# Will this change to a Trainium2 kernel pass its check?

The kernel runs 3 model parts in a row (beit, qwen317, starcoder3) on the 8 cores of one Trainium2 chip. It is written with Tile and Bass and kept as a source tree under src/, which a build step joins into one file. The check builds it, runs it in the instruction-level simulator with the race detector on, and compares the outputs with a reference. The source before the change passes.

## The change

~~~diff
--- /dev/null
+++ b/src/common/gains.py
@@ -0,0 +1,11 @@
+from src.common.types import AF, OP
+def merge(k, w, g, chunks, at, ready):
+    nc, s = k.nc, k.s
+    ready(nc.scalar)
+    ready(nc.vector)
+    for c in range(chunks):
+        b = c + chunks
+        nc.scalar.activation(w[:, b], w[:, b], AF.Copy, scale=g[:, b:b + 1]).then_inc(s.gw, 1)
+        nc.vector.wait_ge(s.gw, at + c + 1)
+        nc.vector.scalar_tensor_tensor(w[:, c], w[:, c], g[:, c:c + 1], w[:, b], op0=OP.mult, op1=OP.add).then_inc(s.gd, 1)
+
--- a/src/common/norm.py
+++ b/src/common/norm.py
@@ -60,15 +60,14 @@
 def rms_finish(k, at, x, g, d, eps, out):
     nc, s, n, q = k.nc, k.s, at.n, at.dve
     _, t, c = x.shape
-    many = out.shape[2] // c
-    xg = block(k.t.nx, t, many * c)
     across(k, n, q, t)
-    twice = x if many == 1 else x.unsqueeze(2).to_broadcast([128, t, many, c])
-    split = (lambda v: v) if many == 1 else (lambda v: v.rearrange("p t (m c) -> p t m c", m=many))
-    nc.vector.tensor_tensor(split(xg), twice, split(long(g, t)), op=OP.mult).then_inc(s.nd, 1)
+    if g is not None:
+        xg = block(k.t.nx, t, c)
+        nc.vector.tensor_tensor(xg, x, long(g, t), op=OP.mult).then_inc(s.nd, 1)
+        x, q = xg, q + 1
     rstd(k, at, n, t, d, eps)
     nc.vector.wait_ge(s.na, at.norm + 1)
-    nc.vector.wait_ge(s.nd, q + 1)
-    nc.vector.tensor_tensor(out, xg, wide(k.t.nrstd[:, :t], many * c), op=OP.mult).then_inc(s.nd, 1)
-    return at._replace(n=n + 1, norm=at.norm + 1, dve=q + 2)
+    nc.vector.wait_ge(s.nd, q)
+    nc.vector.tensor_tensor(out, x, wide(k.t.nrstd[:, :t], c), op=OP.mult).then_inc(s.nd, 1)
+    return at._replace(n=n + 1, norm=at.norm + 1, dve=q + 1)
 
--- a/src/common/sems.py
+++ b/src/common/sems.py
@@ -13,8 +13,8 @@
         bs=one("bs"), bm=one("bm"), br=one("br"), bx=one("bx"),
         sx=one("sx"), sr=one("sr"), sp=one("sp"),
         nd=one("nd"), na=one("na"),
-        ha=one("ha"), hm=one("hm"),
         rd=one("rd"), ra=one("ra"),
+        gw=one("gw"), gd=one("gd"),
         res=one("res"),
         end=many("end", 2),
         got=many("got", EXCHANGES), sent=many("sent", EXCHANGES),
--- a/src/common/types.py
+++ b/src/common/types.py
@@ -8,6 +8,4 @@
     soft: int = 0
     norm: int = 0
     dve: int = 0
-    hid: int = 0
-    xs: int = 0
 
--- a/src/qwen317/plan.py
+++ b/src/qwen317/plan.py
@@ -11,10 +11,11 @@
     *stack(arena.QWEN_W, 0, 4, ("qqkv_w", [128, 16, 512], BF), ("qo_w", [128, 2, 2048], BF)),
     *stack(arena.QWEN_W + 24_576, 0, 5, ("qgu_w", [128, 2, 16, 768], BF), ("qdown_w", [128, 6, 2048], BF)),
     *stack(A + 62_720, 0, 4, ("qcg", [128, 2, 3, 128], F32), ("qsg", [128, 2, 3, 128], F32), ("qcs", [128, 2, 2, 64], BF), ("qg", [128, 2, 128], BF)),
-    *stack(A + 42_752, 3, 5, ("qhall", [128, 256, 16], BF)),
+    *stack(A + 42_752, 3, 4, ("qz", [128, 256, 8], BF)),
+    *stack(A + 42_752, 5, 5, ("qhall", [128, 256, 16], BF)),
     *stack(A + 10_240, 4, 5, ("qgot", [128, 2, 2048], BF), ("qx", [128, 32, 16], F32)),
     *stack(A + 24_576, 4, 5, ("qpart", [128, 2, 2048], BF)),
-    *stack(A + 50_944, 3, 5, ("qhs", [128, 32, 16], BF)),
+    *stack(A + 50_944, 3, 5, ("qhs", [128, 32, 16], BF), ("qzs", [128, 32, 8], BF)),
     *stack(arena.BEIT_W, 4, 4, ("qn", [128, 2, 3, 128], F32), ("qsw", [128, 2, 3, 128], F32), ("qrot", [128, 2, 384], BF), ("qjunk", [128, 2, 3, 128], BF), ("qv", [128, 2, 3, 128], F32), ("qkt", [128, 3, 256], BF),
            ("qval", [128, 2, 128], BF), ("qp", [128, 4, 256], BF), ("qpts", [128, 2, 512], BF), ("qmix", [128, 2, 256], BF)),
     *stack(A, 5, 5, ("qact", [128, 2, 768], F32), ("qhr", [128, 2, 768], BF)),
--- a/src/qwen317/qkv.py
+++ b/src/qwen317/qkv.py
@@ -1,14 +1,13 @@
 from src.common.arena import narrow16, wide
 from src.common.evac import by_act
 from src.common.matmul import accumulate, flip
-from src.common.stream import landed
 from src.common.types import AF, OP
 def product(k, at, m, x):
     nc, s, t, w = k.nc, k.s, k.t, at.w
     nc.tensor.wait_ge(s.got[x], 16)
-    landed(k, nc.tensor, "qwq", "qwk", "qwv")
+    nc.tensor.wait_ge(s.gd, 8)
     nc.tensor.wait_ge(s.fw[w % 2], 2 * (w // 2))
-    accumulate(k, wide(k, w)[:, :512], lambda j: t.qhall[:, m * 128:m * 128 + 128, j], lambda j: t.qqkv_w[:, j, :], 16).then_inc(s.pw, 2)
+    accumulate(k, wide(k, w)[:, :512], lambda j: t.qz[:, m * 128:m * 128 + 128, j], lambda j: t.qqkv_w[:, j, :], 8).then_inc(s.pw, 2)
     nc.scalar.wait_ge(s.pw, 2 * w + 2)
     nc.scalar.copy(t.qn[:, m].rearrange("t h d -> t (h d)"), wide(k, w)[:, :384]).then_inc(s.ra, 1)
     nc.scalar.copy(t.qval[:, m, :], wide(k, w)[:, 384:512]).then_inc(s.fw[w % 2], 2)
--- a/src/qwen317/tokens.py
+++ b/src/qwen317/tokens.py
@@ -4,9 +4,9 @@
 from src.qwen317.plan import vec
 def arrive(k, at, x, y):
     nc, s, t = k.nc, k.s, k.t
-    at = norm.rms_finish(k, at, y, vec(k, "qwen317_g_a"), 1024, 0, t.qhs[:])
+    at = norm.rms_finish(k, at, y, None, 1024, 0, t.qzs[:])
     nc.gpsimd.wait_ge(s.nd, at.dve)
-    exchange.gather(k, x, spread(t.qhall[:]), t.qhs[:].rearrange("p (m t) c -> p m (t c)", t=16))
+    exchange.gather(k, x, spread(t.qz[:]), t.qzs[:].rearrange("p (m t) c -> p m (t c)", t=16))
     return at
 def keep(k, at, y):
     nc, s, t = k.nc, k.s, k.t
@@ -22,10 +22,9 @@
     nc.vector.tensor_tensor(t.qx[:, own, :], t.qx[:, own, :], sums, op=OP.add).then_inc(s.fn[n % 4], 1)
     nc.vector.wait_ge(s.fn[n % 4], n // 4 + 1)
     return norm.rms_sum(k, at._replace(n=n + 1), t.qx[:, own, :])
-def enter_finish(k, at, m, x, sent):
+def enter_finish(k, at, m, x):
     nc, s, t = k.nc, k.s, k.t
     own = slice(16 * m, 16 * m + 16)
-    nc.vector.wait_ge(s.sent[sent], 16)
     at = norm.rms_finish(k, at, t.qx[:, own, :], vec(k, "qwen317_g_m"), 2048, 0, t.qhs[:, own, :])
     nc.gpsimd.wait_ge(s.nd, at.dve)
     exchange.gather(k, x, spread(t.qhall[:])[:, m:m + 1], t.qhs[:, own, :].rearrange("p (m t) c -> p m (t c)", t=16))
--- a/src/schedule.py
+++ b/src/schedule.py
@@ -2,7 +2,9 @@
 from src.beit import attention as b_attn, mlp as b_mlp, plan as beit, qkv as b_qkv, residual as b_res
 from src.common import arena, consts, exchange, norm, sems, stream, vectors
 from src.common.evac import by_act, by_dve
+from src.common.gains import merge
 from src.common.rows import rows
+from src.common.stream import landed
 from src.common.types import At, BF, F32
 from src.common.warm import warm
 from src.qwen317 import attention as q_attn, mlp as q_mlp, plan as qwen, qkv as q_qkv, tables, tokens as q_tok
@@ -54,7 +56,7 @@
     stream.issue(k, beit.loads(k, 1))
     stream.issue(k, qwen.loads(k, 0))
     stream.issue(k, qwen.loads(k, 1, (s.got[7], 16)))
-    stream.issue(k, qwen.loads(k, 2, (s.got[12], 16)))
+    stream.issue(k, qwen.loads(k, 2))
 def section(k):
     nc, s, t = k.nc, k.s, k.t
     begin(k)
@@ -75,7 +77,6 @@
     at = b_mlp.enter_center(k, at, last)
     warm(k, at.n, 2)
     at = b_mlp.enter_finish(k, at, 3, last)
-    tables.build(k)
     at = b_mlp.enter_sum(k, at, (2,), rest)
     warm(k, at.n, 3)
     at = b_mlp.enter_center(k, at, rest)
@@ -92,6 +93,8 @@
         at = b_mlp.turn(k, at, i, made[m])
         at = b_mlp.down(k, at, m, i, n, i)
     b_mlp.send(k, 5, last, (at.w - 2, at.w - 1))
+    tables.build(k)
+    merge(k, t.qqkv_w, qwen.vec(k, "qwen317_g_a"), 8, 0, lambda eng: landed(k, eng, "qwq", "qwk", "qwv"))
     for m in (0, 1):
         made[m] = at.n
         at = b_mlp.up(k, at, m, 4)
@@ -145,13 +148,13 @@
         warm(k, at.n, 3)
         at = q_tok.enter_sum(k, at, m, 9 + m)
         warm(k, at.n, 2)
-        at = q_tok.enter_finish(k, at, m, 11 + m, 7)
+        at = q_tok.enter_finish(k, at, m, 11 + m)
     at = rows(k, at, t.by[:], t.brows[:], by_done, (by_act, by_act))
     y0_ends = (at.n - 2, at.n - 1)
     warm(k, at.n, 4)
     nc.gpsimd.wait_ge(s.got[12], 16)
     publish(k, 8, k.y[0], t.brows[:], y0_ends)
-    stream.issue(k, star.loads(k, 0, (beit_done, attention_done)))
+    stream.issue(k, star.loads(k, 0, (beit_done, attention_done, (s.got[12], 16))))
     made = []
     for m in range(2):
         at = q_mlp.up(k, at, m, 11 + m)
~~~

## Review

The diff moves tables.build in src/schedule.py, adds merge after b_mlp.send, and drops the got[12] guard from qwen.loads(k, 2). This look follows the schedule hunks from line 24 to 103: what stands ahead of the merge, and which loads are issued on which condition?

~~~text
$ cat -n src/schedule.py | sed -n '24,103p'
24	            nc.sync.dma_start(out[:, :], y[:, :])
25	        done = {(k.s.end[1], 4): tensors(n for n in star.USED if n[:4] != "sout")}
26	        done |= {(k.s.got[24 + i], 16): [getattr(t, f"sout{i}")[:]] for i in range(6)}
27	        with tc.tile_critical(name="last", done=done):
28	            star_mlp(k, at)
29	            finish(k, 1, (nc.tensor, nc.scalar, nc.vector, nc.gpsimd))
30	        for m in range(2):
31	            for i in range(3):
32	                nc.sync.dma_start(outs[2][128 * m:128 * m + 128, 1024 * i:1024 * i + 1024], getattr(t, f"sout{3 * m + i}")[:])
33	def finish(k, i, engines):
34	    for eng in engines:
35	        eng.drain().then_inc(k.s.end[i], 1)
36	def begin(k):
37	    nc, s, t = k.nc, k.s, k.t
38	    stream.issue(k, beit.loads(k, 0))
39	    vectors.load(k, nc.scalar, s.vec, t.bvec, [f"beit_{n}" for n in beit.VECTORS[:2]])
40	    for i, n in enumerate("qkv"):
41	        nc.scalar.dma_start(t.bbias[:, i * 128:i * 128 + 128], k.ins[f"beit_b_{n}"][:].unsqueeze(0)).then_inc(s.vec, 16)
42	    norm.table(k)
43	    consts.build(k)
44	    nc.tensor.wait_ge(s.cp, 2)
45	    nc.tensor.wait_ge(s.cd, 6)
46	    warm(k, 0, 20)
47	    vectors.load(k, nc.gpsimd, s.vec2, t.bvec[:, 16:], [f"beit_{n}" for n in beit.VECTORS[2:]])
48	    nc.gpsimd.dma_start(t.brow[:], k.ins["beit_b_up"][:].unsqueeze(0)).then_inc(s.vec2, 16)
49	    vectors.load(k, nc.gpsimd, s.vec2, t.qvec, qwen.VECTORS)
50	    qwen.small(k, nc.gpsimd)
51	    for row, n in ((t.srow, "up"), (t.sbias, "down")):
52	        nc.gpsimd.dma_start(row[:], k.ins[f"starcoder3_b_{n}"][:].unsqueeze(0)).then_inc(s.vec2, 16)
53	    k.pid = nc.sync.partition_id()
54	    stream.issue(k, beit.loads(k, 1))
55	    stream.issue(k, qwen.loads(k, 0))
56	    stream.issue(k, qwen.loads(k, 1, (s.got[7], 16)))
57	    stream.issue(k, qwen.loads(k, 2, (s.got[12], 16)))
58	def section(k):
59	    nc, s, t = k.nc, k.s, k.t
60	    begin(k)
61	    at, turned = b_qkv.run(k, At())
62	    b_qkv.vectors(k)
63	    at = b_res.start(k, at)
64	    nc.gpsimd.wait_ge(s.pn, at.n)
65	    exchange.grant(k, 0)
66	    nc.gpsimd.wait_ge(s.credit[0], 16)
67	    b_attn.ready(k, turned)
68	    at = b_attn.run(k, at, (3, 4, 0, 1, 2), {3: (0, (3,)), 4: (1, (4,)), 2: (2, (0, 1, 2))})
69	    return beit_mlp(k, at)
70	def beit_mlp(k, at):
71	    nc, s, t = k.nc, k.s, k.t
72	    last, rest, made = (3, 4), (0, 1, 2), {}
73	    at = b_mlp.enter_sum(k, at, (0, 1), last)
74	    warm(k, at.n, 2)
75	    at = b_mlp.enter_center(k, at, last)
76	    warm(k, at.n, 2)
77	    at = b_mlp.enter_finish(k, at, 3, last)
78	    tables.build(k)
79	    at = b_mlp.enter_sum(k, at, (2,), rest)
80	    warm(k, at.n, 3)
81	    at = b_mlp.enter_center(k, at, rest)
82	    nc.tensor.wait_ge(s.vec2, b_qkv.VEC2)
83	    made[3] = at.n
84	    at = b_mlp.up(k, at, 3, 3)
85	    at = b_mlp.enter_finish(k, at, 4, rest)
86	    b_mlp.activate(k, 0, made[3])
87	    made[4] = at.n
88	    at = b_mlp.up(k, at, 4, 3)
89	    b_mlp.activate(k, 1, made[4])
90	    for i, m in enumerate(last):
91	        n = at.n
92	        at = b_mlp.turn(k, at, i, made[m])
93	        at = b_mlp.down(k, at, m, i, n, i)
94	    b_mlp.send(k, 5, last, (at.w - 2, at.w - 1))
95	    for m in (0, 1):
96	        made[m] = at.n
97	        at = b_mlp.up(k, at, m, 4)
98	        b_mlp.activate(k, 2 + m, made[m])
99	    y = t.by[:, 48:, :]
100	    norm.table(k)
101	    at = b_mlp.leave(k, at, 5, last)
102	    at = norm.rms_sum(k, at, y)
103	    n = at.n
~~~

Lines 78 and 94 of src/schedule.py show that tables.build moves from before enter_sum to after send, with merge behind it; line 57 loads group 2 after got[12]. Memory of the new tile qz and of the group 2 weights is one hazard. This look follows the diff hunk on src/qwen317/plan.py: where do the tiles lie, and which weights belong to group 2?

~~~text
$ cat -n src/qwen317/plan.py | sed -n '1,60p'
1	from src.common import arena
2	from src.common.arena import stack
3	from src.common.stream import by_features, by_rows
4	from src.common.types import BF, F32
5	VECTORS = ("qwen317_g_a", "qwen317_g_m", "starcoder3_g_m", "starcoder3_b_m")
6	STARTS = (0, 16, 32, 56, 80)
7	A = arena.ACTS
8	ROWS = [
9	    *stack(4_096, 0, 9, ("qvec", [128, 80], BF), ("qvecf", [128, 80], F32), ("qms", [128, 2, 3], F32), ("qy", [128, 32, 16], BF)),
10	    *stack(A + 62_720, 5, 9, ("qrows", [32, 2048], BF)),
11	    *stack(arena.QWEN_W, 0, 4, ("qqkv_w", [128, 16, 512], BF), ("qo_w", [128, 2, 2048], BF)),
12	    *stack(arena.QWEN_W + 24_576, 0, 5, ("qgu_w", [128, 2, 16, 768], BF), ("qdown_w", [128, 6, 2048], BF)),
13	    *stack(A + 62_720, 0, 4, ("qcg", [128, 2, 3, 128], F32), ("qsg", [128, 2, 3, 128], F32), ("qcs", [128, 2, 2, 64], BF), ("qg", [128, 2, 128], BF)),
14	    *stack(A + 42_752, 3, 5, ("qhall", [128, 256, 16], BF)),
15	    *stack(A + 10_240, 4, 5, ("qgot", [128, 2, 2048], BF), ("qx", [128, 32, 16], F32)),
16	    *stack(A + 24_576, 4, 5, ("qpart", [128, 2, 2048], BF)),
17	    *stack(A + 50_944, 3, 5, ("qhs", [128, 32, 16], BF)),
18	    *stack(arena.BEIT_W, 4, 4, ("qn", [128, 2, 3, 128], F32), ("qsw", [128, 2, 3, 128], F32), ("qrot", [128, 2, 384], BF), ("qjunk", [128, 2, 3, 128], BF), ("qv", [128, 2, 3, 128], F32), ("qkt", [128, 3, 256], BF),
19	           ("qval", [128, 2, 128], BF), ("qp", [128, 4, 256], BF), ("qpts", [128, 2, 512], BF), ("qmix", [128, 2, 256], BF)),
20	    *stack(A, 5, 5, ("qact", [128, 2, 768], F32), ("qhr", [128, 2, 768], BF)),
21	    *stack(A + 20_480, 5, 5, ("qhidt", [128, 2, 768], BF)),
22	]
23	def loads(k, part, gate=None):
24	    ins, t = k.ins, k.t
25	    if part == 0:
26	        for n, a, b in (("q", 0, 256), ("k", 256, 384), ("v", 384, 512)):
27	            w = ins[f"qwen317_w_{n}"].rearrange("(h p j) n -> h p j n", p=128, j=8)
28	            yield f"qw{n}", [(t.qqkv_w[:, 8 * h:8 * h + 8, a:b], w[h]) for h in range(2)], gate
29	        yield "qo_w", by_rows(t.qo_w, ins["qwen317_w_o"], 1024), gate
30	    if part < 2:
31	        n = ("gate", "up")[part]
32	        yield f"qw{n}", [d for h in range(2) for d in by_features(t.qgu_w[:, part, 8 * h:8 * h + 8, :], ins[f"qwen317_w_{n}"], h)], gate
33	    else:
34	        yield "qdown", by_rows(t.qdown_w, ins["qwen317_w_down"], 1024), gate
35	def small(k, eng):
36	    ins, t, sem = k.ins, k.t, k.s.vec2
37	    for i, n in enumerate(("cos", "sin")):
38	        eng.dma_start(t.qcs[:, i], ins[f"qwen317_{n}"].rearrange("(m t) d -> t m d", t=128)).then_inc(sem, 16)
39	    for i, n in enumerate(("g_qn", "g_kn")):
40	        eng.dma_start(t.qg[:, i], ins[f"qwen317_{n}"][:].unsqueeze(0).to_broadcast([128, 128])).then_inc(sem, 16)
41	def vec(k, name):
42	    i = VECTORS.index(name)
43	    return k.t.qvecf[:, STARTS[i]:STARTS[i + 1]]
~~~

Lines 14 and 17 of src/qwen317/plan.py place qhall at A+42752 and qhs at A+50944; lines 26 to 34 put the three qkv weights in group 0 and qdown in group 2. vec at line 43 returns a slice of qvecf, so merge on nc.scalar depends on its writer, a hazard. This follows the moved tables.build: what does it write, wait for and increment?

~~~text
$ cat -n src/qwen317/tables.py | sed -n '1,40p'
1	from src.common.types import OP
2	from src.qwen317.config import SCALE
3	def build(k):
4	    nc, s, t = k.nc, k.s, k.t
5	    nc.vector.tensor_copy(t.qvecf[:], t.qvec[:])
6	    for m in range(2):
7	        for h in range(3):
8	            g = t.qg[:, h // 2]
9	            scale = SCALE if h < 2 else 1.0
10	            for a, sign in ((0, -scale), (64, scale)):
11	                here, there = slice(a, a + 64), slice(64 - a, 128 - a)
12	                nc.vector.scalar_tensor_tensor(t.qcg[:, m, h, here], t.qcs[:, 0, m], scale, g[:, here], op0=OP.mult, op1=OP.mult)
13	                last = nc.vector.scalar_tensor_tensor(t.qsg[:, m, h, here], t.qcs[:, 1, m], sign, g[:, there], op0=OP.mult, op1=OP.mult)
14	    last.then_inc(s.cd, 1)
~~~

Line 5 of src/qwen317/tables.py writes qvecf on nc.vector, and line 14 increments s.cd after the last of that stream. merge reads qvecf on nc.scalar after ready, which is landed in src/common/stream.py according to the diff. What does landed wait for, and how does issue treat a gate that is a tuple of pairs?

~~~text
$ cat -n src/common/stream.py | sed -n '1,60p'
1	from src.common.sems import LOADS
2	def issue(k, loads):
3	    nc, ring = k.nc, k.s.ld
4	    for name, dmas, gate in loads:
5	        if gate is not None:
6	            nc.sync.wait_ge(*gate)
7	        for dst, src in dmas:
8	            i = k.dmas
9	            if i >= LOADS:
10	                nc.sync.wait_ge(ring[i % LOADS], 16 * (i // LOADS))
11	            nc.sync.dma_start(dst, src).then_inc(ring[i % LOADS], 16)
12	            k.dmas = i + 1
13	        k.load[name] = (k.dmas - min(len(dmas), LOADS), k.dmas)
14	def landed(k, eng, *names):
15	    for name in names:
16	        for i in range(*k.load[name]):
17	            eng.wait_ge(k.s.ld[i % LOADS], 16 * (i // LOADS + 1))
18	def by_features(dst, w, h):
19	    rows = w.rearrange("(h p j) n -> h j p n", p=128, j=8)
20	    return [(dst[:, j, :], rows[h, j]) for j in range(8)]
21	def by_rows(dst, w, cols):
22	    rows = w.rearrange("(c p) n -> c p n", p=128)
23	    return [(dst[:, c, a:a + cols], rows[c, :, a:a + cols]) for c in range(rows.shape[0]) for a in range(0, w.shape[1], cols)]
~~~

The diff's merge waits on s.gw and raises s.gw and s.gd, while line 14 of src/qwen317/tables.py raises s.cd. This grep follows that semaphore and the vector tile qvecf: who increments s.cd, which engines wait for it at which value, and who else touches qvecf or qvec, or waits on vec2?

~~~text
$ grep -rnE 's\.cd\b|\bcd=|qvecf|qvec\b|vec2|VEC2|\bgw\b|\bgd\b' src
src/qwen317/tables.py:5:    nc.vector.tensor_copy(t.qvecf[:], t.qvec[:])
src/qwen317/tables.py:14:    last.then_inc(s.cd, 1)
src/qwen317/plan.py:9:    *stack(4_096, 0, 9, ("qvec", [128, 80], BF), ("qvecf", [128, 80], F32), ("qms", [128, 2, 3], F32), ("qy", [128, 32, 16], BF)),
src/qwen317/plan.py:36:    ins, t, sem = k.ins, k.t, k.s.vec2
src/qwen317/plan.py:43:    return k.t.qvecf[:, STARTS[i]:STARTS[i + 1]]
src/qwen317/qkv.py:28:    nc.vector.wait_ge(s.cd, 13)
src/schedule.py:45:    nc.tensor.wait_ge(s.cd, 6)
src/schedule.py:47:    vectors.load(k, nc.gpsimd, s.vec2, t.bvec[:, 16:], [f"beit_{n}" for n in beit.VECTORS[2:]])
src/schedule.py:48:    nc.gpsimd.dma_start(t.brow[:], k.ins["beit_b_up"][:].unsqueeze(0)).then_inc(s.vec2, 16)
src/schedule.py:49:    vectors.load(k, nc.gpsimd, s.vec2, t.qvec, qwen.VECTORS)
src/schedule.py:52:        nc.gpsimd.dma_start(row[:], k.ins[f"starcoder3_b_{n}"][:].unsqueeze(0)).then_inc(s.vec2, 16)
src/schedule.py:82:    nc.tensor.wait_ge(s.vec2, b_qkv.VEC2)
src/common/consts.py:21:    nc.vector.memset(t.zeros[:], 0.0).then_inc(s.cd, 1)
src/common/consts.py:22:    nc.vector.memset(t.ones[:], 1.0).then_inc(s.cd, 1)
src/common/consts.py:23:    nc.vector.memset(t.one[:], 1.0).then_inc(s.cd, 1)
src/common/consts.py:24:    nc.vector.memset(t.eps[:, 0:1], 1e-6).then_inc(s.cd, 1)
src/common/consts.py:25:    nc.vector.memset(t.eps[:, 1:2], 1e-5).then_inc(s.cd, 1)
src/common/consts.py:28:        nc.vector.tensor_reduce(t.sel[:], t.ident[:].rearrange("k (r p) -> k p r", p=16), axis=AX.X, op=OP.add).then_inc(s.cd, 1)
src/common/sems.py:11:        vec=one("vec"), vec2=one("vec2"),
src/common/sems.py:12:        cp=one("cp"), cd=one("cd"),
src/beit/ln.py:13:    nc.scalar.wait_ge(s.cd, 6)
src/beit/qkv.py:9:VEC, VEC2 = 16 * 5, 16 * 17
src/beit/qkv.py:16:    nc.vector.tensor_copy(t.bvecf[:, :16], t.bvec[:, :16]).then_inc(s.cd, 1)
src/beit/qkv.py:37:    nc.vector.wait_ge(s.vec2, VEC2)
src/beit/qkv.py:38:    nc.vector.tensor_copy(t.bvecf[:, 16:], t.bvec[:, 16:]).then_inc(s.cd, 1)
src/beit/qkv.py:39:    nc.vector.wait_ge(s.cd, 10)
src/beit/qkv.py:40:    nc.vector.tensor_tensor(t.lsbo[:], vec(k, "ls_a"), vec(k, "b_o"), op=OP.mult).then_inc(s.cd, 1)
src/beit/qkv.py:41:    nc.vector.tensor_tensor(t.lsbd[:], vec(k, "ls_m"), vec(k, "b_down"), op=OP.mult).then_inc(s.cd, 1)
src/beit/qkv.py:54:        eng.wait_ge(s.cd, 7)
src/beit/qkv.py:58:        last.then_inc(s.cd, 1)
src/beit/qkv.py:63:    nc.tensor.wait_ge(s.cd, 9)
src/beit/residual.py:17:        nc.vector.wait_ge(s.cd, 11)
~~~

landed waits on the s.ld rings that nc.sync raises. The grep shows one vector wait for s.cd at 13, src/qwen317/qkv.py:28, and no nc.scalar wait above 6 by name; src/beit/qkv.py:54 uses a loop variable. The three-pair gate of star.loads is open: how are gates unpacked there, and who uses landed?

~~~text
$ grep -rnE 'gate|landed\(|stream\.issue' src
src/main.py:10:        "qwen317_w_gate": cols, "qwen317_w_up": cols, "qwen317_w_down": rows,
src/starcoder3/mlp.py:11:    landed(k, nc.tensor, "sup")
src/starcoder3/mlp.py:27:    landed(k, nc.tensor, "sdown0", "sdown1")
src/starcoder3/plan.py:19:def loads(k, part, gates):
src/starcoder3/plan.py:21:    for gate in gates:
src/starcoder3/plan.py:22:        k.nc.sync.wait_ge(*gate)
src/qwen317/mlp.py:9:    for i, name in enumerate(("gate", "up")):
src/qwen317/mlp.py:11:        landed(k, nc.tensor, f"qw{name}")
src/qwen317/mlp.py:29:    landed(k, nc.tensor, "qdown")
src/qwen317/plan.py:23:def loads(k, part, gate=None):
src/qwen317/plan.py:28:            yield f"qw{n}", [(t.qqkv_w[:, 8 * h:8 * h + 8, a:b], w[h]) for h in range(2)], gate
src/qwen317/plan.py:29:        yield "qo_w", by_rows(t.qo_w, ins["qwen317_w_o"], 1024), gate
src/qwen317/plan.py:31:        n = ("gate", "up")[part]
src/qwen317/plan.py:32:        yield f"qw{n}", [d for h in range(2) for d in by_features(t.qgu_w[:, part, 8 * h:8 * h + 8, :], ins[f"qwen317_w_{n}"], h)], gate
src/qwen317/plan.py:34:        yield "qdown", by_rows(t.qdown_w, ins["qwen317_w_down"], 1024), gate
src/qwen317/attention.py:44:    landed(k, nc.tensor, "qo_w")
src/qwen317/qkv.py:9:    landed(k, nc.tensor, "qwq", "qwk", "qwv")
src/schedule.py:38:    stream.issue(k, beit.loads(k, 0))
src/schedule.py:54:    stream.issue(k, beit.loads(k, 1))
src/schedule.py:55:    stream.issue(k, qwen.loads(k, 0))
src/schedule.py:56:    stream.issue(k, qwen.loads(k, 1, (s.got[7], 16)))
src/schedule.py:57:    stream.issue(k, qwen.loads(k, 2, (s.got[12], 16)))
src/schedule.py:154:    stream.issue(k, star.loads(k, 0, (beit_done, attention_done)))
src/schedule.py:159:    stream.issue(k, star.loads(k, 1, ((s.pw, 2 * at.w),)))
src/common/stream.py:4:    for name, dmas, gate in loads:
src/common/stream.py:5:        if gate is not None:
src/common/stream.py:6:            nc.sync.wait_ge(*gate)
src/common/stream.py:14:def landed(k, eng, *names):
src/common/softmax.py:8:    nc.vector.tensor_reduce(mx, scores, axis=AX.X, op=OP.max, negate=True).then_inc(s.sx, 1)
src/beit/mlp.py:30:    landed(k, nc.tensor, "bup_w")
src/beit/mlp.py:46:    landed(k, nc.tensor, "bdown_w")
src/beit/ln.py:8:    landed(k, nc.vector, f"bx{m}")
src/beit/attention.py:13:    landed(k, nc.tensor, "bpos", "bo_w")
src/beit/qkv.py:45:    landed(k, nc.tensor, "bwq", "bwk", "bwv")
src/beit/residual.py:8:    landed(k, nc.tensor, "bxr")
~~~

The s.cd list names src/beit/qkv.py:54 as a wait by a loop engine and src/qwen317/qkv.py:28 as the wait for 13. The latter stands in a file of the diff. What reads come after the wait?

~~~text
$ cat -n src/qwen317/qkv.py | sed -n '1,60p'
1	from src.common.arena import narrow16, wide
2	from src.common.evac import by_act
3	from src.common.matmul import accumulate, flip
4	from src.common.stream import landed
5	from src.common.types import AF, OP
6	def product(k, at, m, x):
7	    nc, s, t, w = k.nc, k.s, k.t, at.w
8	    nc.tensor.wait_ge(s.got[x], 16)
9	    landed(k, nc.tensor, "qwq", "qwk", "qwv")
10	    nc.tensor.wait_ge(s.fw[w % 2], 2 * (w // 2))
11	    accumulate(k, wide(k, w)[:, :512], lambda j: t.qhall[:, m * 128:m * 128 + 128, j], lambda j: t.qqkv_w[:, j, :], 16).then_inc(s.pw, 2)
12	    nc.scalar.wait_ge(s.pw, 2 * w + 2)
13	    nc.scalar.copy(t.qn[:, m].rearrange("t h d -> t (h d)"), wide(k, w)[:, :384]).then_inc(s.ra, 1)
14	    nc.scalar.copy(t.qval[:, m, :], wide(k, w)[:, 384:512]).then_inc(s.fw[w % 2], 2)
15	    return at._replace(w=w + 1)
16	def rotate(k, at, m):
17	    nc, s, t = k.nc, k.s, k.t
18	    qk, v, sw, ms, rd, ra = t.qn[:, m], t.qv[:, m], t.qsw[:, m], t.qms[:, m], 3 * m, 4 * m + 1
19	    nc.scalar.wait_ge(s.ra, ra)
20	    for h in range(3):
21	        last = nc.scalar.activation(t.qjunk[:, m, h], qk[:, h], AF.Square, accum_out=ms[:, h:h + 1])
22	    last.then_inc(s.ra, 1)
23	    nc.scalar.wait_ge(s.ra, ra + 1)
24	    nc.scalar.activation(ms, ms, AF.Ln, bias=t.eps[:, 0:1], scale=1.0 / 128).then_inc(s.ra, 1)
25	    nc.scalar.wait_ge(s.ra, ra + 2)
26	    nc.scalar.activation(ms, ms, AF.Exp, scale=-0.5).then_inc(s.ra, 1)
27	    nc.vector.wait_ge(s.ra, ra)
28	    nc.vector.wait_ge(s.cd, 13)
29	    nc.vector.tensor_tensor(sw[:, :, :64], qk[:, :, 64:], t.qsg[:, m, :, :64], op=OP.mult)
30	    nc.vector.tensor_tensor(sw[:, :, 64:], qk[:, :, :64], t.qsg[:, m, :, 64:], op=OP.mult)
31	    nc.vector.tensor_tensor(v, qk, t.qcg[:, m], op=OP.mult).then_inc(s.rd, 1)
32	    nc.vector.wait_ge(s.rd, rd + 1)
33	    nc.vector.tensor_tensor(v, v, sw, op=OP.add).then_inc(s.rd, 1)
34	    nc.vector.wait_ge(s.rd, rd + 2)
35	    nc.vector.wait_ge(s.ra, ra + 3)
36	    nc.vector.tensor_tensor(t.qrot[:, m, :].rearrange("t (h d) -> t h d", h=3), v, ms.unsqueeze(2).to_broadcast([128, 3, 128]), op=OP.mult).then_inc(s.rd, 1)
37	    return at
38	def turn(k, at, m):
39	    n = at.n
40	    k.nc.tensor.wait_ge(k.s.rd, 3 * m + 3)
41	    flip(k, n, k.t.qrot[:, m, :], 3)
42	    by_act(k, k.t.qkt[:, :, m * 128:m * 128 + 128], narrow16(k, n)[:, :384].rearrange("p (h q) -> p h q", h=3), (k.s.pn, n + 1), k.s.fn[n % 4])
43	    return at._replace(n=n + 1)
~~~

The diff places merge right after tables.build, which follows b_mlp.send, line 94 of src/schedule.py, and activate, turn, down and send precede it. Which semaphores does nc.scalar wait for in those functions, and could any of them be raised by nc.vector after the copy in tables.build?

~~~text
$ cat -n src/beit/mlp.py | sed -n '1,80p'
1	from src.beit import residual
2	from src.beit.plan import vec
3	from src.common import exchange, norm
4	from src.common.arena import narrow, narrow16, wide
5	from src.common.evac import by_act, by_dve
6	from src.common.matmul import accumulate, flip, fold
7	from src.common.stream import landed
8	from src.common.types import AF
9	def own(k, tiles):
10	    return slice(16 * tiles[0], 16 * tiles[-1] + 16)
11	def enter_sum(k, at, x_in, tiles):
12	    nc, t, n, o = k.nc, k.t, at.n, own(k, tiles)
13	    for x in x_in:
14	        nc.tensor.wait_ge(k.s.got[x], 16)
15	    sums = fold(k, n, [t.bgot[:, m, :] for m in tiles], 8)
16	    at = residual.add(k, at._replace(n=n + 1), n, sums, "ls_a", o.start, o.stop, t.bxt[:, o, :])
17	    return norm.ln_sum(k, at, t.bxt[:, o, :])
18	def enter_center(k, at, tiles):
19	    return norm.ln_center(k, at, k.t.bxt[:, own(k, tiles), :], 1024)
20	def enter_finish(k, at, x, tiles):
21	    nc, s, t, o = k.nc, k.s, k.t, own(k, tiles)
22	    at = norm.ln_finish(k, at, vec(k, "g_m"), vec(k, "b_m"), 1024, 0, t.bhs[:, o, :])
23	    nc.gpsimd.wait_ge(s.nd, at.dve)
24	    exchange.gather(k, x, t.bhall[:, 8 * o.start:8 * o.stop, :].rearrange("p (m r t) c -> p m r (t c)", r=8, t=16),
25	                    t.bhs[:, o, :].rearrange("p (m t) c -> p m (t c)", t=16))
26	    return residual.add_bias(k, at, o.start, o.stop)
27	def up(k, at, m, x):
28	    nc, s, t, n = k.nc, k.s, k.t, at.n
29	    nc.tensor.wait_ge(s.got[x], 16)
30	    landed(k, nc.tensor, "bup_w")
31	    nc.tensor.wait_ge(s.fn[n % 4], n // 4)
32	    accumulate(k, narrow(k, n), lambda j: t.bhall[:, m * 128:m * 128 + 128, j], lambda j: t.bup_w[:, j, :], 8, t.brow[:]).then_inc(s.pn, 1)
33	    return at._replace(n=n + 1)
34	def activate(k, i, n):
35	    nc, s = k.nc, k.s
36	    nc.scalar.wait_ge(s.pn, n + 1)
37	    nc.scalar.activation(k.t.bhr[:, i % 2, :], narrow(k, n), AF.Gelu_apprx_tanh).then_inc(s.fn[n % 4], 1)
38	def turn(k, at, i, made):
39	    n = at.n
40	    k.nc.tensor.wait_ge(k.s.fn[made % 4], made // 4 + 1)
41	    flip(k, n, k.t.bhr[:, i % 2, :], 4)
42	    by_dve(k, k.t.bhidt[:, i % 2, :], narrow16(k, n)[:, :512], (k.s.pn, n + 1), k.s.fn[n % 4])
43	    return at._replace(n=n + 1)
44	def down(k, at, m, i, turned, sent):
45	    nc, s, t, w = k.nc, k.s, k.t, at.w
46	    landed(k, nc.tensor, "bdown_w")
47	    nc.tensor.wait_ge(s.fn[turned % 4], turned // 4 + 1)
48	    nc.tensor.wait_ge(s.fw[w % 2], 2 * (w // 2))
49	    for h in range(2):
50	        cols = slice(h * 512, h * 512 + 512)
51	        accumulate(k, wide(k, w)[:, cols], lambda c: t.bhidt[:, i % 2, c * 128:c * 128 + 128], lambda c: t.bdown_w[:, c, cols], 4).then_inc(s.pw, 1)
52	        (nc.scalar if h else nc.vector).wait_ge(s.sent[sent], 16)
53	        (by_act if h else by_dve)(k, t.bpart[:, m, cols], wide(k, w)[:, cols], (s.pw, 2 * w + 1 + h), s.fw[w % 2])
54	    return at._replace(w=w + 1)
55	def send(k, x, tiles, ends):
56	    nc, s, t = k.nc, k.s, k.t
57	    for w in ends:
58	        nc.gpsimd.wait_ge(s.fw[w % 2], 2 * (w // 2) + 2)
59	    a, b = tiles[0], tiles[-1] + 1
60	    exchange.scatter(k, x, t.bgot[:, a:b, :], t.bpart[:, a:b, :])
61	def leave(k, at, x_in, tiles):
62	    t, n, o = k.t, at.n, own(k, tiles)
63	    k.nc.tensor.wait_ge(k.s.got[x_in], 16)
64	    sums = fold(k, n, [t.bgot[:, m, :] for m in tiles], 8)
65	    return residual.add(k, at._replace(n=n + 1), n, sums, "ls_m", o.start, o.stop, t.by[:, o, :])
~~~

src/starcoder3/plan.py:21-22 unpack gates in a loop, so three pairs are valid. src/beit/mlp.py:36, 52 and 53 show the last nc.scalar waits before merge, on s.pn, s.sent and s.pw; none follows src/qwen317/tables.py:5. How does the race detector judge order: by happens-before over semaphores, or by simulated time?

~~~text
$ grep -rnE '[Rr]ace.{0,60}(detect|order|semaphore|happens|engine)|happens.before|vector.?clock' docs
(library or docs, not printed)
~~~

Open beside qvecf: remote writes of qhall at A+42752, src/qwen317/plan.py:14, over qz while a slow core reads block 1. In which order does src/schedule.py place both products, attention, and the gathers 11 and 12?

~~~text
$ cat -n src/schedule.py | sed -n '100,168p'
100	    norm.table(k)
101	    at = b_mlp.leave(k, at, 5, last)
102	    at = norm.rms_sum(k, at, y)
103	    n = at.n
104	    at = b_mlp.turn(k, at, 2, made[0])
105	    at = b_mlp.down(k, at, 0, 2, n, 2)
106	    at = q_tok.arrive(k, at, 7, y)
107	    made[2] = at.n
108	    at = b_mlp.up(k, at, 2, 4)
109	    b_mlp.activate(k, 4, made[2])
110	    for i, m in ((3, 1), (4, 2)):
111	        n = at.n
112	        at = b_mlp.turn(k, at, i, made[m])
113	        at = b_mlp.down(k, at, m, i, n, 2)
114	    b_mlp.send(k, 6, rest, range(at.w - 3, at.w))
115	    exchange.grant(k, 1)
116	    warm(k, at.n, 8)
117	    return qwen_layer(k, at, y, (s.pw, 2 * at.w))
118	def publish(k, x, y, out, ends):
119	    for n in ends:
120	        k.nc.gpsimd.wait_ge(k.s.fn[n % 4], n // 4 + 1)
121	    exchange.gather_rows(k, x, y[:, :].rearrange("(m r p) f -> m r p f", p=16, r=8), out)
122	def qwen_layer(k, at, y, beit_done):
123	    nc, s, t = k.nc, k.s, k.t
124	    u = at.soft
125	    norm.table(k)
126	    for m in range(2):
127	        at = q_qkv.product(k, at, m, 7)
128	        at = q_qkv.rotate(k, at, m)
129	    nc.gpsimd.wait_ge(s.credit[1], 16)
130	    for m in range(2):
131	        n = at.n
132	        at = q_qkv.turn(k, at, m)
133	        at = q_attn.score(k, at, m, n)
134	    for m in range(2):
135	        at = q_attn.mix(k, at, m, u + 2 * m)
136	        if m == 0:
137	            for eng in (nc.scalar, nc.vector):
138	                eng.wait_ge(s.sent[6], 16)
139	        at = q_attn.project(k, at, m, at.n - 1, 9 + m)
140	    attention_done = (s.pw, 2 * at.w)
141	    at = q_tok.keep(k, at, y)
142	    at = b_mlp.leave(k, at, 6, (0, 1, 2))
143	    by_done = (s.nd, at.dve)
144	    for m in range(2):
145	        warm(k, at.n, 3)
146	        at = q_tok.enter_sum(k, at, m, 9 + m)
147	        warm(k, at.n, 2)
148	        at = q_tok.enter_finish(k, at, m, 11 + m, 7)
149	    at = rows(k, at, t.by[:], t.brows[:], by_done, (by_act, by_act))
150	    y0_ends = (at.n - 2, at.n - 1)
151	    warm(k, at.n, 4)
152	    nc.gpsimd.wait_ge(s.got[12], 16)
153	    publish(k, 8, k.y[0], t.brows[:], y0_ends)
154	    stream.issue(k, star.loads(k, 0, (beit_done, attention_done)))
155	    made = []
156	    for m in range(2):
157	        at = q_mlp.up(k, at, m, 11 + m)
158	        made.append(at.w - 1)
159	    stream.issue(k, star.loads(k, 1, ((s.pw, 2 * at.w),)))
160	    nc.sync.wait_ge(s.got[16], 16)
161	    for m in range(2):
162	        at = q_mlp.down(k, at, m, made[m], 9 + m)
163	        q_attn.send(k, 13 + m, m, (at.w - 2, at.w - 1))
164	    norm.table(k)
165	    for m in range(2):
166	        warm(k, at.n, 6)
167	        n = at.n
168	        at = q_tok.leave(k, at, m, 13 + m)
~~~

Lines 126 to 148 of src/schedule.py put both products and both projects before gathers 11 and 12. The diff adds qzs behind qhs, 1,024 bytes from A+50944, thus at A+51968, open until its neighbours are known. Which other stacks place tiles in phases 3 to 5 near those offsets?

~~~text
$ grep -rnE 'stack\(|^(ACTS|QWEN_W|BEIT_W|A) =|A \+|_W =|ACTS' src
src/starcoder3/plan.py:5:A, Q = arena.ACTS, arena.QWEN_W
src/starcoder3/plan.py:7:    *stack(14_848, 0, 9, ("srow", [1, 768], BF)),
src/starcoder3/plan.py:8:    *stack(6_144, 0, 9, ("sbias", [1, 3072], BF)),
src/starcoder3/plan.py:9:    *stack(arena.BEIT_W, 5, 7, ("sup0_w", [128, 16, 768], BF)),
src/starcoder3/plan.py:10:    *stack(Q, 5, 7, ("sup1_w", [128, 8, 768], BF), ("sdown0_w", [128, 2, 3072], BF)),
src/starcoder3/plan.py:11:    *stack(Q + 24_576, 6, 7, ("shall", [128, 256, 24], BF), ("sdown1_w", [128, 4, 3072], BF), ("sgot", [128, 2, 3072], BF)),
src/starcoder3/plan.py:12:    *stack(A + 33_280, 6, 7, ("sx", [128, 32, 24], F32), ("shs", [128, 32, 24], BF), ("shr", [128, 2, 768], BF)),
src/starcoder3/plan.py:13:    *stack(A, 7, 7, ("spart", [128, 2, 3072], BF), ("shidt", [128, 2, 768], BF)),
src/starcoder3/plan.py:14:    *stack(A + 18_432, 7, 7, ("srows", [16, 6, 1024], BF)),
src/starcoder3/plan.py:15:    *stack(A + 42_752, 7, 7, *((f"sout{i}", [128, 1024], BF) for i in range(6))),
src/qwen317/plan.py:7:A = arena.ACTS
src/qwen317/plan.py:9:    *stack(4_096, 0, 9, ("qvec", [128, 80], BF), ("qvecf", [128, 80], F32), ("qms", [128, 2, 3], F32), ("qy", [128, 32, 16], BF)),
src/qwen317/plan.py:10:    *stack(A + 62_720, 5, 9, ("qrows", [32, 2048], BF)),
src/qwen317/plan.py:11:    *stack(arena.QWEN_W, 0, 4, ("qqkv_w", [128, 16, 512], BF), ("qo_w", [128, 2, 2048], BF)),
src/qwen317/plan.py:12:    *stack(arena.QWEN_W + 24_576, 0, 5, ("qgu_w", [128, 2, 16, 768], BF), ("qdown_w", [128, 6, 2048], BF)),
src/qwen317/plan.py:13:    *stack(A + 62_720, 0, 4, ("qcg", [128, 2, 3, 128], F32), ("qsg", [128, 2, 3, 128], F32), ("qcs", [128, 2, 2, 64], BF), ("qg", [128, 2, 128], BF)),
src/qwen317/plan.py:14:    *stack(A + 42_752, 3, 5, ("qhall", [128, 256, 16], BF)),
src/qwen317/plan.py:15:    *stack(A + 10_240, 4, 5, ("qgot", [128, 2, 2048], BF), ("qx", [128, 32, 16], F32)),
src/qwen317/plan.py:16:    *stack(A + 24_576, 4, 5, ("qpart", [128, 2, 2048], BF)),
src/qwen317/plan.py:17:    *stack(A + 50_944, 3, 5, ("qhs", [128, 32, 16], BF)),
src/qwen317/plan.py:18:    *stack(arena.BEIT_W, 4, 4, ("qn", [128, 2, 3, 128], F32), ("qsw", [128, 2, 3, 128], F32), ("qrot", [128, 2, 384], BF), ("qjunk", [128, 2, 3, 128], BF), ("qv", [128, 2, 3, 128], F32), ("qkt", [128, 3, 256], BF),
src/qwen317/plan.py:20:    *stack(A, 5, 5, ("qact", [128, 2, 768], F32), ("qhr", [128, 2, 768], BF)),
src/qwen317/plan.py:21:    *stack(A + 20_480, 5, 5, ("qhidt", [128, 2, 768], BF)),
src/common/arena.py:4:FIXED, BEIT_W, ACTS, QWEN_W = 0, 18_432, 43_008, 113_664
src/common/arena.py:5:def stack(offset, born, dies, *items):
src/common/consts.py:3:ROWS = stack(
src/common/consts.py:6:) + stack(13_824, 0, 9, ("zeros", [128, 512], BF))
src/beit/plan.py:8:    *stack(1_920, 0, 9, ("bvec", [128, 64], BF), ("bvecf", [128, 64], F32), ("lsbo", [128, 8], F32), ("lsbd", [128, 8], F32),
src/beit/plan.py:11:    *stack(arena.BEIT_W, 0, 3, ("bqkv_w", [128, 3, 8, 128], BF), ("bo_w", [128, 1024], BF), ("bup_w", [128, 8, 512], BF), ("bdown_w", [128, 4, 1024], BF)),
src/beit/plan.py:12:    *stack(arena.ACTS, 0, 0, ("bx", [128, 5, 1024], BF), ("bh0", [128, 8, 640], BF), ("bxn", [128, 2, 1024], BF)),
src/beit/plan.py:13:    *stack(arena.ACTS, 1, 4, ("bgot", [128, 5, 1024], BF)),
src/beit/plan.py:14:    *stack(arena.ACTS + 10_240, 1, 3, ("bhall", [128, 640, 8], BF)),
src/beit/plan.py:15:    *stack(arena.ACTS + 20_480, 1, 1, ("bpts", [128, 2, 640], BF), ("bmix", [128, 128], BF)),
src/beit/plan.py:16:    *stack(arena.ACTS + 24_576, 0, 3, ("bpart", [128, 5, 1024], BF)),
src/beit/plan.py:17:    *stack(arena.ACTS + 34_816, 0, 4, ("bxt", [128, 80, 8], F32), ("bhs", [128, 80, 8], BF)),
src/beit/plan.py:18:    *stack(arena.ACTS + 38_656, 0, 1, ("bqkv", [128, 5, 384], BF), ("bqkt", [128, 3, 640], BF), ("bpos", [128, 2, 1152], BF), ("bp", [128, 2, 2, 640], BF)),
src/beit/plan.py:19:    *stack(arena.ACTS + 38_656, 2, 3, ("bhr", [128, 2, 512], BF), ("bhidt", [128, 2, 512], BF)),
src/beit/plan.py:20:    *stack(arena.ACTS + 56_064, 0, 0, ("bxr", [80, 1024], BF), ("bbias", [1, 384], BF)),
src/beit/plan.py:21:    *stack(12_288, 0, 0, ("bbiasf", [128, 384], F32)),
src/beit/plan.py:22:    *stack(arena.ACTS + 56_064, 1, 6, ("nx", [128, 512], F32), ("nsq", [128, 512], F32)),
(42 lines in all)
~~~

src/beit/plan.py:19 ends bhr and bhidt at A+42752 (A+38656 plus 2,048 plus 2,048), and nx starts at A+56064 by line 22, so qzs at A+51968 plus 512 bytes clears both. Open: does the detector in lib count the activation scale operand as a read, and by what order does it judge?

~~~text
$ grep -rnE 'class .*[Rr]ace|[Rr]ace.?[Dd]etect.{0,80}(read|write|order|engine|clock)|happens.before|unordered access|not ordered' lib/concourse
(library or docs, not printed)
~~~

Order likely comes from semaphores; whether the scale operand counts as a read stays open. No printed wait before merge puts nc.scalar behind src/qwen317/tables.py:5. Does the check report qvecf as a race between nc.vector and nc.scalar?

## Verdict

1. The change folds g_a into qqkv_w through merge on nc.scalar and nc.vector, gathers half-width qz, and moves tables.build directly before merge.
2. Weightiest risk: src/qwen317/tables.py:5 writes qvecf on nc.vector; vec (src/qwen317/plan.py:41-43) returns a slice of it, which merge reads on nc.scalar as scale. Before, rms_finish read g on nc.vector. Now ready is landed (src/common/stream.py:14-17), which waits for the weight DMAs on s.ld alone. tables.py:14 raises s.cd after the tables; the wait for 13 is on nc.vector at src/qwen317/qkv.py:28, after merge. The last nc.scalar waits before merge (src/beit/mlp.py:36, 52 and 53) concern s.pn, s.sent and s.pw. Nothing orders the copy before the read: it should fire.
3. Memory: qz starts at A+42752 where bhr and bhidt end (src/beit/plan.py:19); qzs, A+51968 to A+52480, ends before nx at A+56064 (line 22). This point is closed.
4. Remote qhall writes over qz: src/schedule.py:126-148 puts both products before the projects and gathers 11 and 12; the sender's wait for got[9+m] in enter_sum was not read, so this is likely safe but open.
5. Gates: src/starcoder3/plan.py:21-22 loops over the pairs. This point is closed. The wait of product for s.gd at 8 needs eight merge steps, which supply it.
6. The detector's rule for the scale operand was not read; a read of that tile is likely counted.

Forecast: data race.

## The check

~~~text
tile_stack_beit_qwen317_starcoder3.py: 33 modules, 1235 lines
E   concourse.bass_interp.WorkerRaceCondition: Worker process crashed during simulation: 1 (exit code 1), 2 (exit code 1), 3 (exit code 1), 4 (exit code 1), 5 (exit code 1), 6 (exit code 1), 7 (exit code 1), 8 (exit code 1)
E   Worker 1 raised bass_rust.RaceCondition: Single-core race (core 0)
E   READ(timed_kernel/qvecf_142) without proper synchronization with prior op WRITE(timed_kernel/qvecf_142) which is DVE instruction #105, but this READ is only synchronized with DVE instructions through #103.
E   Prior Instruction I-1347 : DVE TensorCopy out=[dt.float32@timed_kernel/qvecf_142_set:[[80, 128], [1, 80]]] in=[dt.bfloat16@timed_kernel/qvec_141_set:[[80, 128], [1, 80]]]  layer=timed_kernel
E   Current Instruction I-1384 : ACT Activation wait:S[ld3]>=64 out=[dt.bfloat16@timed_kernel/qqkv_w_146_set+4096:[[8192, 128], [1, 512]]] in=[dt.bfloat16@timed_kernel/qqkv_w_146_set+4096:[[8192, 128], [1, 512]], 0, dt.float32@timed_kernel/qvecf_142_set+8:[[80, 128], [1, 1]], 0] func=ActivationFunctionType.Copy  update:S[gw]++1 layer=timed_kernel
E   Prior WRITE AP: PhysicalAccessPattern(ap=[[80, 128], [1, 80]], offset=0, dtype=dt.float32, dynamic_ap_info=None, memref='timed_kernel/qvecf_142', memsetref='timed_kernel/qvecf_142_set', shape_register=None, bass_ap=None)
E   Current READ AP: PhysicalAccessPattern(ap=[[80, 128], [1, 1]], offset=8, dtype=dt.float32, dynamic_ap_info=None, memref='timed_kernel/qvecf_142', memsetref='timed_kernel/qvecf_142_set', shape_register=None, bass_ap=None)
E   Shadow view of prior WRITE:671
E   Shadow view of current READ:696
E   Prior Instruction Traceback:
E     File "test_sim_stack_beit_qwen317_starcoder3.py", line 1161, in test_tile_stack_beit_qwen317_starcoder3
E       _rtest()
E     File "test_sim_stack_beit_qwen317_starcoder3.py", line 867, in test_tile_stack_beit_qwen317_starcoder3
E       _ret = tile_stack_beit_qwen317_starcoder3_kernel(tc, ins, outs)
E     File "src/main.py:14, in tile_stack_beit_qwen317_starcoder3_kernel
E       schedule__run(tc, ins, outs)
E     File "src/schedule.py:23, in schedule__run
E       at = schedule__section(k)
E     File "src/schedule.py:71, in schedule__section
E       return schedule__beit_mlp(k, at)
E     File "src/schedule.py:96, in schedule__beit_mlp
E       qwen317_tables__build(k)
E     File "src/qwen317/tables.py:5, in qwen317_tables__build
E       nc.vector.tensor_copy(t.qvecf[:], t.qvec[:])
E   Current Instruction Traceback:
E     File "test_sim_stack_beit_qwen317_starcoder3.py", line 1161, in test_tile_stack_beit_qwen317_starcoder3
E       _rtest()
E     File "test_sim_stack_beit_qwen317_starcoder3.py", line 867, in test_tile_stack_beit_qwen317_starcoder3
E       _ret = tile_stack_beit_qwen317_starcoder3_kernel(tc, ins, outs)
E     File "src/main.py:14, in tile_stack_beit_qwen317_starcoder3_kernel
E       schedule__run(tc, ins, outs)
E     File "src/schedule.py:23, in schedule__run
E       at = schedule__section(k)
E     File "src/schedule.py:71, in schedule__section
E       return schedule__beit_mlp(k, at)
E     File "src/schedule.py:97, in schedule__beit_mlp
E       common_gains__merge(k, t.qqkv_w, qwen317_plan__vec(k, "qwen317_g_a"), 8, 0, lambda eng: common_stream__landed(k, eng, "qwq", "qwk", "qwv"))
E     File "src/common/gains.py:8, in common_gains__merge
E       nc.scalar.activation(w[:, b], w[:, b], common_types__AF.Copy, scale=g[:, b:b + 1]).then_inc(s.gw, 1)
E   caused by RuntimeError: in instruction I-1384: OpDebugInfo(OpDebugInfoData { op_name: None, tensorizer_id: None, filename: Some("tile_stack_beit_qwen317_starcoder3.py"), lineno: Some(29), bass_funcname: Some("common_gains__merge"), kernel_name: Some("test_tile_stack_beit_qwen317_starcoder3:timed_kernel"), 
E   (The other workers' errors are in this exception's `raised`, and on stderr.)
1 failed
~~~

## Finding the cause

The check answered yes: nc.scalar's read of qvecf at src/common/gains.py:8 is unordered behind the DVE copy at src/qwen317/tables.py:5. A wait on s.cd at 13 is the candidate cure, so its count matters. Which engines raise s.cd between src/beit/qkv.py lines 16 and 58, and how often in total?

~~~text
$ cat -n src/beit/qkv.py | sed -n '8,66p'
8	from src.common.warm import warm
9	VEC, VEC2 = 16 * 5, 16 * 17
10	ORDER = "S0 S1 X0 T0 X1 T1 B0 S2 X2 W0 Q0 T2 S3 X3 W1 Q1 F0 T3 S4 X4 W2 Q2 F1 T4 W3 Q3 F2 W4 Q4 F3 F4".split()
11	def run(k, at):
12	    nc, s, t = k.nc, k.s, k.t
13	    groups = [g for g in ORDER if g[0] in "BTQF"]
14	    slot = {(g[0], int(g[1])): at.n + i for i, g in enumerate(groups)}
15	    nc.vector.wait_ge(s.vec, VEC)
16	    nc.vector.tensor_copy(t.bvecf[:, :16], t.bvec[:, :16]).then_inc(s.cd, 1)
17	    for g in ORDER:
18	        kind, m = g[0], int(g[1])
19	        if kind == "S":
20	            ln.stats(k, m)
21	        elif kind == "X":
22	            ln.scale(k, m, slot)
23	        elif kind == "W":
24	            done = sum(x[0] in "BTQF" for x in ORDER[:ORDER.index(g)])
25	            warm(k, at.n + done, 2)
26	        elif kind == "T":
27	            ln.turn(k, m, slot["T", m])
28	        elif kind == "B":
29	            fold_norm(k, slot["B", 0])
30	        elif kind == "Q":
31	            product(k, m, slot["Q", m], slot["T", m], slot["B", 0])
32	        else:
33	            turn_heads(k, m, slot["F", m], slot["Q", m])
34	    return at._replace(n=at.n + len(groups)), [slot["F", m] for m in range(5)]
35	def vectors(k):
36	    nc, s, t = k.nc, k.s, k.t
37	    nc.vector.wait_ge(s.vec2, VEC2)
38	    nc.vector.tensor_copy(t.bvecf[:, 16:], t.bvec[:, 16:]).then_inc(s.cd, 1)
39	    nc.vector.wait_ge(s.cd, 10)
40	    nc.vector.tensor_tensor(t.lsbo[:], vec(k, "ls_a"), vec(k, "b_o"), op=OP.mult).then_inc(s.cd, 1)
41	    nc.vector.tensor_tensor(t.lsbd[:], vec(k, "ls_m"), vec(k, "b_down"), op=OP.mult).then_inc(s.cd, 1)
42	def fold_norm(k, n):
43	    nc, s, t = k.nc, k.s, k.t
44	    nc.tensor.wait_ge(s.vec, VEC)
45	    landed(k, nc.tensor, "bwq", "bwk", "bwv")
46	    nc.tensor.wait_ge(s.fn[n % 4], n // 4)
47	    bias = vec(k, "b_a", f32=False)
48	    bank = narrow(k, n)[:, :384]
49	    accumulate(k, bank, lambda j: bias[:, j:j + 1].to_broadcast([128, 128]), lambda j: t.bqkv_w[:, :, j, :], 8, t.bbias[:]).then_inc(s.pn, 1)
50	    nc.vector.wait_ge(s.pn, n + 1)
51	    nc.vector.tensor_copy(t.bbiasf[:], bank).then_inc(s.fn[n % 4], 1)
52	    for eng, half in ((nc.vector, range(5)), (nc.scalar, range(5, 8))):
53	        eng.wait_ge(s.pn, n + 1)
54	        eng.wait_ge(s.cd, 7)
55	        for j in half:
56	            w, g = t.bqkv_w[:, :, j, :], vec(k, "g_a")[:, j:j + 1]
57	            last = nc.vector.tensor_scalar(w, w, g, None, op0=OP.mult) if eng is nc.vector else nc.scalar.activation(w, w, AF.Copy, scale=g)
58	        last.then_inc(s.cd, 1)
59	def product(k, m, n, turned, bias):
60	    nc, s, t = k.nc, k.s, k.t
61	    nc.tensor.wait_ge(s.fn[n % 4], n // 4)
62	    nc.tensor.wait_ge(s.fn[turned % 4], turned // 4 + 1)
63	    nc.tensor.wait_ge(s.cd, 9)
64	    bank = narrow(k, n)[:, :384]
65	    accumulate(k, bank, lambda j: t.bh0[:, j, m * 128:m * 128 + 128], lambda j: t.bqkv_w[:, :, j, :], 8).then_inc(s.pn, 1)
66	    nc.vector.wait_ge(s.pn, n + 1)
~~~

src/beit/qkv.py raises s.cd at lines 16, 38, 40 and 41 on nc.vector, and at 58 on nc.vector and nc.scalar: six on top of the six that line 45 of src/schedule.py waits for; tables.py:14 makes 13. What counts do rstd and rms_finish in src/common/norm.py assume without g?

~~~text
$ cat -n src/common/norm.py | sed -n '1,75p'
1	from src.common.arena import narrow
2	from src.common.types import AF, AX, OP
3	from src.common.vectors import long, wide
4	def table(k):
5	    k.nc.scalar.preload_act_table_set("natural_log_exp_and_others")
6	def block(tile, t, c):
7	    return tile[:, :t * c].rearrange("p (t c) -> p t c", c=c)
8	def across(k, n, step, t):
9	    nc, s = k.nc, k.s
10	    nc.tensor.wait_ge(s.fn[n % 4], n // 4)
11	    nc.tensor.wait_ge(s.nd, step)
12	    nc.tensor.matmul(narrow(k, n)[:, :t], k.t.ones[:], k.t.nsum[:, :t], start=True, stop=True).then_inc(s.pn, 1)
13	def rstd(k, at, n, t, d, eps):
14	    nc, s = k.nc, k.s
15	    r = k.t.nrstd[:, :t]
16	    nc.scalar.wait_ge(s.pn, n + 1)
17	    nc.scalar.activation(r, narrow(k, n)[:, :t], AF.Ln, bias=k.t.eps[:, eps:eps + 1], scale=1.0 / d).then_inc(s.fn[n % 4], 1)
18	    nc.scalar.wait_ge(s.fn[n % 4], n // 4 + 1)
19	    nc.scalar.activation(r, r, AF.Exp, scale=-0.5).then_inc(s.na, 1)
20	def ln_sum(k, at, x):
21	    nc, s = k.nc, k.s
22	    nc.vector.wait_ge(s.nd, at.dve)
23	    nc.vector.tensor_reduce(k.t.nsum[:, :x.shape[1]], x, axis=AX.X, op=OP.add).then_inc(s.nd, 1)
24	    return at._replace(dve=at.dve + 1)
25	def ln_center(k, at, x, d):
26	    nc, s, n, q = k.nc, k.s, at.n, at.dve
27	    _, t, c = x.shape
28	    cent, sq = block(k.t.nx, t, c), block(k.t.nsq, t, c)
29	    across(k, n, q, t)
30	    nc.vector.wait_ge(s.pn, n + 1)
31	    nc.vector.scalar_tensor_tensor(cent, wide(narrow(k, n)[:, :t], c), -1.0 / d, x, op0=OP.mult, op1=OP.add).then_inc(s.fn[n % 4], 1)
32	    nc.vector.wait_ge(s.fn[n % 4], n // 4 + 1)
33	    nc.vector.tensor_tensor(sq, cent, cent, op=OP.mult).then_inc(s.nd, 1)
34	    nc.vector.wait_ge(s.nd, q + 1)
35	    nc.vector.tensor_reduce(k.t.nsum[:, :t], sq, axis=AX.X, op=OP.add).then_inc(s.nd, 1)
36	    return at._replace(n=n + 1, dve=q + 2)
37	def ln_finish(k, at, g, b, d, eps, out):
38	    nc, s, n, q = k.nc, k.s, at.n, at.dve
39	    _, t, c = out.shape
40	    cent, sq = block(k.t.nx, t, c), block(k.t.nsq, t, c)
41	    across(k, n, q, t)
42	    nc.vector.wait_ge(s.nd, q)
43	    nc.vector.tensor_tensor(sq, cent, long(g, t), op=OP.mult).then_inc(s.nd, 1)
44	    rstd(k, at, n, t, d, eps)
45	    nc.vector.wait_ge(s.na, at.norm + 1)
46	    nc.vector.wait_ge(s.nd, q + 1)
47	    nc.vector.tensor_tensor(sq, sq, wide(k.t.nrstd[:, :t], c), op=OP.mult).then_inc(s.nd, 1)
48	    nc.vector.wait_ge(s.nd, q + 2)
49	    nc.vector.tensor_tensor(out, sq, long(b, t), op=OP.add).then_inc(s.nd, 1)
50	    return at._replace(n=n + 1, norm=at.norm + 1, dve=q + 3)
51	def rms_sum(k, at, x):
52	    nc, s, q = k.nc, k.s, at.dve
53	    _, t, c = x.shape
54	    sq = block(k.t.nsq, t, c)
55	    nc.vector.wait_ge(s.nd, q)
56	    nc.vector.tensor_tensor(sq, x, x, op=OP.mult).then_inc(s.nd, 1)
57	    nc.vector.wait_ge(s.nd, q + 1)
58	    nc.vector.tensor_reduce(k.t.nsum[:, :t], sq, axis=AX.X, op=OP.add).then_inc(s.nd, 1)
59	    return at._replace(dve=q + 2)
60	def rms_finish(k, at, x, g, d, eps, out):
61	    nc, s, n, q = k.nc, k.s, at.n, at.dve
62	    _, t, c = x.shape
63	    across(k, n, q, t)
64	    if g is not None:
65	        xg = block(k.t.nx, t, c)
66	        nc.vector.tensor_tensor(xg, x, long(g, t), op=OP.mult).then_inc(s.nd, 1)
67	        x, q = xg, q + 1
68	    rstd(k, at, n, t, d, eps)
69	    nc.vector.wait_ge(s.na, at.norm + 1)
70	    nc.vector.wait_ge(s.nd, q)
71	    nc.vector.tensor_tensor(out, x, wide(k.t.nrstd[:, :t], c), op=OP.mult).then_inc(s.nd, 1)
72	    return at._replace(n=n + 1, norm=at.norm + 1, dve=q + 1)
~~~

src/common/norm.py lines 60 to 72 advance s.nd by one without g and return dve=q+1, so that path is consistent. The patch puts a wait on nc.scalar for the total of 13 on s.cd between tables.build and merge. Does the race on qvecf disappear, and does the remainder of the kernel pass?

The message names a READ of qvecf by the ACT Activation at src/common/gains.py:8, not ordered after the DVE TensorCopy at src/qwen317/tables.py:5; ACT is ordered only up to DVE instruction #103, and the copy is #105. The change moved tables.build to src/schedule.py:96 and set merge at line 97, whose ready callback, landed, waits only for weight DMAs on the s.ld rings. The increment after the copy is at tables.py:14, on s.cd. Its total is 13: six from the constants, one each at src/beit/qkv.py lines 16, 38, 40 and 41, two at line 58, one at tables.py:14. ACT has no wait for 13, so its first merge instruction can run beside the copy.

~~~diff
--- a/src/schedule.py
+++ b/src/schedule.py
@@ -94,6 +94,7 @@
         at = b_mlp.down(k, at, m, i, n, i)
     b_mlp.send(k, 5, last, (at.w - 2, at.w - 1))
     tables.build(k)
+    nc.scalar.wait_ge(s.cd, 13)
     merge(k, t.qqkv_w, qwen.vec(k, "qwen317_g_a"), 8, 0, lambda eng: landed(k, eng, "qwq", "qwk", "qwv"))
     for m in (0, 1):
         made[m] = at.n
~~~

The race on qvecf should vanish, because s.cd reaches 13 only after tables.py:14, which follows the copy on nc.vector. The kernel will likely pass; the remaining doubt is a rounding difference from the merged bfloat16 weights against the reference tolerance.

~~~text
tile_stack_beit_qwen317_starcoder3.py: 33 modules, 1236 lines
Relative error of output 0 in the simulator: 3.371e-03
Relative error of output 1 in the simulator: 4.900e-03
Relative error of output 2 in the simulator: 5.469e-03
1 passed
~~~

## Why

The change moved tables.build in src/schedule.py to just before merge. There, src/qwen317/tables.py:5 writes qvecf on nc.vector, and src/common/gains.py:8 reads it on nc.scalar as the scale of an activation. Before that read, merge's ready callback waited only on the s.ld rings of the three weight loads. The check raised RaceCondition on qvecf: ACT was synchronized with DVE through instruction #103, while the copy was #105. Adding nc.scalar.wait_ge(s.cd, 13) between tables.build and merge, and nothing else, made the kernel pass; the increment at tables.py:14 stands after the copy on the same engine.

In these runs, waiting for the weights alone left the copy of the scale unordered, whereas a further wait on s.cd held, as does nc.scalar's wait for 7 at src/beit/qkv.py:54 ahead of the scaling at line 57.

Read before the verdict: src/schedule.py:24-103, src/qwen317/plan.py:1-60, src/qwen317/tables.py:1-40, src/common/stream.py:1-60, src/qwen317/qkv.py:1-60, src/beit/mlp.py:1-80, src/schedule.py:100-168.
